# Will this change to a Trainium2 kernel pass its check?

The kernel runs 3 model parts in a row (vith, stable3, phimoe) on the 8 cores of one Trainium2 chip. It is written with Tile and Bass and kept as a source tree under src/, which a build step joins into one file. The check builds it, runs it in the instruction-level simulator with the race detector on, and compares the outputs with a reference. The source before the change passes.

## The change

~~~diff
--- a/src/common/norm.py
+++ b/src/common/norm.py
@@ -4,9 +4,13 @@
     for i in quarters:
         op = k.dve.bn_stats(k.t.st[rows, n % 3, i, :], x[:, i * w : (i + 1) * w])
     return op
-def root(k, n, rows, last):
+def whole(k, n, x, rows):
+    for i, cols in enumerate((slice(0, 512), slice(512, 1024), slice(1024, 1280))):
+        op = k.dve.bn_stats(k.t.st[rows, n % 3, i, :], x[:, cols])
+    return op
+def root(k, n, rows, last, pieces=4):
     s, dve = k.s, k.dve
-    st, mv = k.t.st[rows, n % 3], k.t.mv[rows, n % 3]
+    st, mv = k.t.st[rows, n % 3, :pieces], k.t.mv[rows, n % 3]
     last.then_inc(s.n_st, 1)
     dve.wait_ge(s.n_st, n + 1)
     dve.bn_aggr(mv[:, 0:2], st[:]).then_inc(s.n_ag, 1)
--- a/src/vith/embed.py
+++ b/src/vith/embed.py
@@ -4,11 +4,14 @@
 from src.common.stream import N
 ROWS = slice(0, 128)
 def stats(k, t):
-    for name, quarters in (("x0a", range(2)), ("x0b", range(2, 4))) if t == 0 else ((f"x{t}", range(4)),):
+    for name in ("x0a", "x0b") if t == 0 else (f"x{t}",):
         n = N[name]
         k.dve.wait_ge(k.s.ld[n % 16], 16 * (n // 16 + 1))
-        last = norm.part(k, t, k.t.xs[:, t], ROWS, 1280, quarters)
-    norm.root(k, t, ROWS, last)
+        if t == 0:
+            last = norm.part(k, t, k.t.xs[:, t], ROWS, 1280, range(2 * n, 2 * n + 2))
+        else:
+            last = norm.whole(k, t, k.t.xs[:, t], ROWS)
+    norm.root(k, t, ROWS, last, 3 + (t == 0))
 def center(k, t, after_a):
     k.dve.wait_ge(k.s.a_full, after_a)
     norm.center(k, t, k.t.xs[:, t], ROWS, k.t.xn[:, t % 2])
--- a/src/vith/finish.py
+++ b/src/vith/finish.py
@@ -24,7 +24,7 @@
     rows = slice(32 * u, 32 * u + 32)
     k.dve.wait_ge(k.s.d_free, after_d)
     x, out = k.t.y0[rows, :], k.t.n1[rows, :]
-    norm.root(k, n, rows, norm.part(k, n, x, rows, 1280, range(4)))
+    norm.root(k, n, rows, norm.whole(k, n, x, rows), 3)
     norm.center(k, n, x, rows, out)
 def flip_group(k, n, g, d):
     s, T, u = k.s, k.t, GROUPS[g]
--- a/src/vith/order.py
+++ b/src/vith/order.py
@@ -25,12 +25,11 @@
     warm.start(k, 80)
     warm.table(k, FN.Exp)
     consts.make_sel(k)
-    for t in range(2):
-        embed.stats(k, t)
-    embed.center(k, 0, 0)
+    embed.stats(k, 0)
     prep.bias_columns(k)
     prep.to_float(k, 0, 20, N["b_a"], 1)
-    prep.scale_weights(k, k.act, "qk", range(8, 10), k.s.wsc)
+    embed.center(k, 0, 0)
+    embed.stats(k, 1)
     prep.scale_weights(k, k.dve, "qk", range(8), k.s.wsc)
     exchange.hello(k)
     embed.center(k, 1, 0)
@@ -47,6 +46,7 @@
     def columns(t, a):
         return qkv.columns(k, t, a, rows[t])
     a = flip(a)
+    prep.scale_weights(k, k.act, "qk", range(8, 10), k.s.wsc)
     a = bias = prep.bias_row(k, "qk", a)
     idle(k, a, 3)
     qkv.project(k, "qk", 0, a + 1, bias, js=range(5))
@@ -78,24 +78,26 @@
     for t in range(2):
         a = project(a)
     a = columns(4, a)
-    a = prep.bias_row(k, "v", a)
-    a = qkv.project(k, "v", 0, a, a)
     a = columns(5, a)
     out_proj.add_bias(k)
     return a, d
 def attention(k, a, d):
     cols, held = a, None
+    def ring(k, a):
+        return k.pa[a % 2], max(a - 1, cols)
     def value_rows(t, a):
-        return qkv.project(k, "v", t, a, 0, lambda k, a: (k.pa[a % 2], max(a - 1, cols)))
+        return qkv.project(k, "v", t, a, bias, ring)
     for i in range(2):
         d = attend.row_max(k, 0, i, d, cols)
+    a = bias = prep.bias_row(k, "v", a, ring)
+    a = value_rows(0, a)
+    d = scored = attend.row_max(k, 0, 2, d, cols)
     a = value_rows(1, a)
-    d = scored = attend.row_max(k, 0, 2, d, cols)
-    for i in range(2, 4):
-        a = value_rows(i, a)
     for n in range(4):
         if n < 3:
             d = attend.row_max(k, n + 1, 0, d, cols)
+        if n < 2:
+            a = value_rows((2, 5)[n], a)
         d = lifted = attend.lift_part(k, n, d, scored)
         if n < 3:
             d = attend.row_max(k, n + 1, 1, d, cols)
@@ -107,13 +109,13 @@
             if n == 2:
                 out_proj.send_mix(k, 0, d)
         else:
-            a = value_rows(4, a)
+            a = value_rows(3, a)
         if n < 3:
             d = scored = attend.row_max(k, n + 1, 2, d, cols)
         for j in range(1, 3):
             a = attend.weights(k, n, j, a, lifted)
             if n == 0 and j == 1:
-                a = value_rows(5, a)
+                a = value_rows(4, a)
         held = a
     warm.keep_d(k, d, k.t.qkT[:, 0, :512], 5)
     d = attend.values(k, 3, d, held)
--- a/src/vith/prep.py
+++ b/src/vith/prep.py
@@ -22,9 +22,9 @@
     lo, n = COLS["b_a"][0], N["b_a"]
     k.dve.wait_ge(k.s.ld[n % 16], 16 * (n // 16 + 1))
     k.dve.tensor_copy(k.t.bcol_a[:, :, 0], k.t.cols[:, lo : lo + 10])
-def bias_row(k, part, a):
+def bias_row(k, part, a, ring=deep):
     s, t, pe, act = k.s, k.t, k.pe, k.act
-    slot, free = deep(k, a)
+    slot, free = ring(k, a)
     n = 160 * len(part)
     for x in (*(f"w_{x}" for x in part), *(f"b_{x}" for x in part)):
         pe.wait_ge(s.ld[N[x] % 16], 16 * (N[x] // 16 + 1))
~~~

## Review

The change reorders scaling and bias work in src/vith/order.py. What order of instructions and counters does src/vith/order.py set before the change?

~~~text
$ cat -n src/vith/order.py | sed -n '1,80p'
1	from src.common import arena, consts, exchange, warm
2	from src.common.stream import N
3	from src.common.types import FN
4	from src.phimoe import load as phimoe_load
5	from src.phimoe import route
6	from src.stable3 import load as stable3_load
7	from src.stable3 import qkv as qkv3
8	from src.stable3 import weights
9	from src.vith import attend, embed, finish, load, mlp, norm2, out_proj, prep, qkv
10	from src.vith.config import GROUPS, HID, TILES
11	def idle(k, a, count):
12	    slot, free = arena.deep(k, a + 1)
13	    k.pe.wait_ge(k.s.a_free, free)
14	    for _ in range(count):
15	        k.pe.matmul(slot[:, 0, :], k.t.eye[:], k.t.xs[:, 0, :512], start=True, stop=True)
16	def front(k):
17	    load.first(k)
18	    load.second(k)
19	    stable3_load.small(k)
20	    phimoe_load.early(k)
21	    load.output(k)
22	    stable3_load.early(k)
23	    load.third(k)
24	    consts.make(k)
25	    warm.start(k, 80)
26	    warm.table(k, FN.Exp)
27	    consts.make_sel(k)
28	    for t in range(2):
29	        embed.stats(k, t)
30	    embed.center(k, 0, 0)
31	    prep.bias_columns(k)
32	    prep.to_float(k, 0, 20, N["b_a"], 1)
33	    prep.scale_weights(k, k.act, "qk", range(8, 10), k.s.wsc)
34	    prep.scale_weights(k, k.dve, "qk", range(8), k.s.wsc)
35	    exchange.hello(k)
36	    embed.center(k, 1, 0)
37	    for t in range(2, 4):
38	        embed.stats(k, t)
39	    a = d = 0
40	    flipped, rows = [], []
41	    def flip(a):
42	        flipped.append(embed.flip_tile(k, len(flipped), a))
43	        return flipped[-1]
44	    def project(a):
45	        rows.append(qkv.project(k, "qk", len(rows), a, max(bias, flipped[len(rows)])))
46	        return rows[-1]
47	    def columns(t, a):
48	        return qkv.columns(k, t, a, rows[t])
49	    a = flip(a)
50	    a = bias = prep.bias_row(k, "qk", a)
51	    idle(k, a, 3)
52	    qkv.project(k, "qk", 0, a + 1, bias, js=range(5))
53	    a = flip(a)
54	    a = qkv.project(k, "qk", 0, a, bias, js=range(5, 10))
55	    rows.append(a)
56	    embed.center(k, 2, flipped[0])
57	    embed.stats(k, 4)
58	    embed.center(k, 3, flipped[1])
59	    a = project(a)
60	    a = columns(0, a)
61	    a = flip(a)
62	    embed.stats(k, 5)
63	    embed.center(k, 4, flipped[2])
64	    a = columns(1, a)
65	    idle(k, a, 4)
66	    a = project(a)
67	    a = flip(a)
68	    embed.center(k, 5, flipped[3])
69	    prep.scale_weights(k, k.dve, "v", range(10), k.s.wsv)
70	    prep.to_float(k, 20, 45, N["b_down"], 2)
71	    weights.bias_columns(k)
72	    prep.to_float(k, 45, 117, N["b_p"], 3)
73	    a = columns(2, a)
74	    a = flip(a)
75	    a = project(a)
76	    a = flip(a)
77	    a = columns(3, a)
78	    for t in range(2):
79	        a = project(a)
80	    a = columns(4, a)
~~~

The front of src/vith/order.py runs scale_weights on k.act and k.dve, lines 33 and 34. How do lines 78 to 150 use the returned a and d for columns, bias_row, value rows and the ring?

~~~text
$ cat -n src/vith/order.py | sed -n '78,150p'
78	    for t in range(2):
79	        a = project(a)
80	    a = columns(4, a)
81	    a = prep.bias_row(k, "v", a)
82	    a = qkv.project(k, "v", 0, a, a)
83	    a = columns(5, a)
84	    out_proj.add_bias(k)
85	    return a, d
86	def attention(k, a, d):
87	    cols, held = a, None
88	    def value_rows(t, a):
89	        return qkv.project(k, "v", t, a, 0, lambda k, a: (k.pa[a % 2], max(a - 1, cols)))
90	    for i in range(2):
91	        d = attend.row_max(k, 0, i, d, cols)
92	    a = value_rows(1, a)
93	    d = scored = attend.row_max(k, 0, 2, d, cols)
94	    for i in range(2, 4):
95	        a = value_rows(i, a)
96	    for n in range(4):
97	        if n < 3:
98	            d = attend.row_max(k, n + 1, 0, d, cols)
99	        d = lifted = attend.lift_part(k, n, d, scored)
100	        if n < 3:
101	            d = attend.row_max(k, n + 1, 1, d, cols)
102	        else:
103	            warm.keep_d(k, d, k.t.qkT[:, 0, :512], 2)
104	        a = attend.weights(k, n, 0, a, lifted)
105	        if n:
106	            d = attend.values(k, n - 1, d, held)
107	            if n == 2:
108	                out_proj.send_mix(k, 0, d)
109	        else:
110	            a = value_rows(4, a)
111	        if n < 3:
112	            d = scored = attend.row_max(k, n + 1, 2, d, cols)
113	        for j in range(1, 3):
114	            a = attend.weights(k, n, j, a, lifted)
115	            if n == 0 and j == 1:
116	                a = value_rows(5, a)
117	        held = a
118	    warm.keep_d(k, d, k.t.qkT[:, 0, :512], 5)
119	    d = attend.values(k, 3, d, held)
120	    return a, d
121	def owner(k, a, d):
122	    out_proj.send_mix(k, 1, d)
123	    warm.keep_d(k, d, k.t.qkT[:, 0, :512], 8)
124	    weights.combine(k, 0)
125	    a, d = out_proj.flip_mix(k, a, d)
126	    warm.keep_d(k, d, k.t.qkT[:, 0, :512], 2)
127	    after = a, d
128	    for j in range(1, 4):
129	        weights.combine(k, j)
130	    for cols in (slice(0, 640), slice(640, 960), slice(960, 1280)):
131	        d = out_proj.project(k, cols, d, *after)
132	        last = norm2.part(k, 6, cols, d)
133	    phimoe_load.first(k, d)
134	    norm2.rows(k, 6, last)
135	    norm2.send_first(k, 6)
136	    a = weights.bias(k, a)
137	    a, d = norm2.columns(k, 6, a, d)
138	    norm2.send(k, a, d)
139	    norm2.add_bias(k, 6)
140	    some = k.t.raw3[:, 0, 0].rearrange("p j c -> p (j c)")[:, :512]
141	    warm.keep_d(k, d, some, 12)
142	    warm.table(k, FN.Gelu_apprx_tanh)
143	    for j in range(4, 6):
144	        weights.combine(k, j)
145	    a, d = norm2.first_columns(k, a, d)
146	    k.pe.wait_ge(k.s.a_free, a - 1)
147	    for _ in range(3):
148	        k.pe.matmul(k.pa[a % 2][:, 0, :], k.t.eye[:], some, start=True, stop=True)
149	    return a, d
150	def fold(k, g, d):
~~~

Lines 86 to 120 give cols, held and the value_rows ring. The diff issues value_rows(5) at n equal 1, after held was set at the end of n equal 0. Which counts do values, weights, lift_part and row_max wait on, and which v tiles does values read?

~~~text
$ cat -n src/vith/attend.py | sed -n '1,80p'
1	from src.common.flip import blocks
2	from src.common.softmax import exp_scores, lift, neg_max, weigh
3	from src.common.types import AX
4	def queries(n):
5	    return n % 2, n // 2, slice(n // 2 * 384, n // 2 * 384 + 384)
6	def row_max(k, n, i, d, after_a):
7	    T, ps = k.t, k.pd[d % 2]
8	    h, u, _ = queries(n)
9	    i += 3 * u
10	    k.pe.wait_ge(k.s.a_free, after_a)
11	    pieces = [(ps[:, x, :384], T.qkT[:, h, i * 128 : i * 128 + 128], T.qkT[:, 2 + h, x * 384 : x * 384 + 384], True, True) for x in range(2)]
12	    return neg_max(k, d, pieces, ps[:, :, :384], T.qk[:, i, h, 80:81], AX.XY)
13	def lift_part(k, n, d, after):
14	    T, out = k.t, blocks(k.pd[d % 2], 3, 128)
15	    h, u, cols = queries(n)
16	    rows = [T.qk[:, 3 * u + i, h, :] for i in range(3)]
17	    return lift(k, d, max(after, d - 1), out, rows, out.rearrange("p i n -> p (i n)"), T.qkT[:, h, cols])
18	def weights(k, n, j, a, after):
19	    T, ps = k.t, k.pa[a % 2]
20	    h, _, cols = queries(n)
21	    k.pe.wait_ge(k.s.d_free, after)
22	    pieces = [(ps[:, x, :384], T.qkT[:, 2 + h, j * 256 + x * 128 : j * 256 + x * 128 + 128], T.qkT[:, h, cols], True, True) for x in range(2)]
23	    return exp_scores(k, a, pieces, [(T.P[:, h, 2 * j : 2 * j + 2, cols], ps[:, :, :384])])
24	def values(k, n, d, after_a):
25	    s, T, pe = k.s, k.t, k.pe
26	    h, u, _ = queries(n)
27	    sums = k.pd[d % 2][:, 0, :243].rearrange("p (i e) -> p i e", e=81)
28	    pe.wait_ge(s.a_free, after_a)
29	    pe.wait_ge(s.d_free, max(d - 1, 0))
30	    for j in range(6):
31	        for i in range(3):
32	            lo = (3 * u + i) * 128
33	            op = pe.matmul(sums[:, i, :], T.P[:, h, j, lo : lo + 128], T.v[:, j, h, :], start=j == 0 and i == 0, stop=j == 5, skip_group_check=True)
34	    op.then_inc(s.d_full, 1)
35	    return weigh(k, d, n, sums, 3, T.mix[:, 3 * u : 3 * u + 3, h * 80 : h * 80 + 80])
~~~

What does qkv.project in src/vith/qkv.py write, and which engine and counts does it use with the ring and after arguments?

~~~text
$ cat -n src/vith/qkv.py | sed -n '1,80p'
1	from src.common.arena import deep
2	from src.common.flip import blocks
3	from src.vith.config import KT
4	from src.vith.prep import PARTS
5	def project(k, part, t, a, after_a, ring=deep, js=range(KT)):
6	    s, T, pe, act = k.s, k.t, k.pe, k.act
7	    slot, free = ring(k, a)
8	    out = slot[:, 0, : 160 * len(part)]
9	    if js[0] == 0:
10	        pe.wait_ge(s.a_free, max(free, after_a))
11	        pe.wait_ge(s.wsc if part == "qk" else s.wsv, 2 if part == "qk" else 1)
12	    for j in js:
13	        pe.matmul(out, T.hT[:, j, t * 128 : t * 128 + 128], T.w_qkv[:, PARTS[part], j], start=j == 0, stop=False)
14	    if js[-1] < KT - 1:
15	        return a
16	    pe.matmul(out, T.rows4[:], T.row_qkv[:, PARTS[part]].rearrange("p s n -> p (s n)"), start=False, stop=True).then_inc(s.a_full, 1)
17	    act.wait_ge(s.cst, 3)
18	    act.wait_ge(s.a_full, a + 1)
19	    heads = out.rearrange("p (h e) -> p h e", e=80)
20	    act.copy(T.qk[:, t, :, :80] if part == "qk" else T.v[:, t, :, :80], heads).then_inc(s.a_free, 1)
21	    return a + 1
22	def columns(k, t, a, after_a):
23	    s, T = k.s, k.t
24	    slot, free = deep(k, a)
25	    out = blocks(slot, 4, 128)
26	    k.pe.wait_ge(s.a_free, max(free, after_a))
27	    for i in range(4):
28	        op = k.pe.transpose(out[:, i, :], T.qk[:, t, i, :], T.eye[:])
29	    op.then_inc(s.a_full, 1)
30	    k.act.wait_ge(s.a_full, a + 1)
31	    k.act.copy(T.qkT[:, :, t * 128 : t * 128 + 128], out).then_inc(s.a_free, 1)
32	    return a + 1
~~~

values in src/vith/attend.py reads T.v for j 0 to 5 and waits a_free for held; project in src/vith/qkv.py writes T.v on act with one a_free increment. Hazard one: value_rows(5) comes after held. The lines read did not show the bodies imported in src/vith/attend.py line 2. Which engine and which counts do exp_scores, neg_max, lift and weigh in src/common/softmax.py use?

~~~text
$ cat -n src/common/softmax.py | sed -n '1,70p'
1	from src.common.types import FN, OP, SCALE
2	def multiply(k, pieces):
3	    for out, lhsT, rhs, start, stop in pieces:
4	        op = k.pe.matmul(out, lhsT, rhs, start=start, stop=stop)
5	    return op
6	def neg_max(k, d, pieces, scores, out, axis):
7	    s = k.s
8	    k.pe.wait_ge(s.d_free, max(d - 1, 0))
9	    multiply(k, pieces).then_inc(s.d_full, 1)
10	    k.dve.wait_ge(s.d_full, d + 1)
11	    k.dve.tensor_reduce(out, scores, axis, OP.max, negate=True).then_inc(s.d_free, 1)
12	    return d + 1
13	def lift(k, d, after, blocks, sources, moved, out):
14	    s = k.s
15	    k.pe.wait_ge(s.d_free, after)
16	    for i, src in enumerate(sources):
17	        op = k.pe.transpose(blocks[:, i, :], src, k.t.eye[:])
18	    op.then_inc(s.d_full, 1)
19	    k.dve.wait_ge(s.d_full, d + 1)
20	    k.dve.tensor_copy(out, moved).then_inc(s.d_free, 1)
21	    return d + 1
22	def exp_scores(k, a, pieces, moves):
23	    s = k.s
24	    k.pe.wait_ge(s.a_free, max(a - 1, 0))
25	    multiply(k, pieces).then_inc(s.a_full, 1)
26	    k.act.wait_ge(s.a_full, a + 1)
27	    for out, scores in moves:
28	        op = k.act.activation(out, scores, FN.Exp, scale=SCALE)
29	    op.then_inc(s.a_free, 1)
30	    return a + 1
31	def weigh(k, d, n, sums, count, out):
32	    s, dve = k.s, k.dve
33	    r = k.t.rcp[:, n % 2, :count]
34	    dve.wait_ge(s.d_full, d + 1)
35	    dve.reciprocal(r, sums[:, :, 80]).then_inc(s.rv, 1)
36	    dve.wait_ge(s.rv, n + 1)
37	    dve.tensor_tensor(out, sums[:, :, :80], r.unsqueeze(2).to_broadcast([128, count, 80]), OP.mult).then_inc(s.d_free, 1)
38	    return d + 1
~~~

exp_scores in src/common/softmax.py line 24 waits a_free for a minus 1, and lift and neg_max wait d_free from dve; hazard one therefore lacks a wait in these lines. The change also moves scale_weights and bias_row calls in src/vith/order.py. Hazards two and three: wsc increments on two engines, a bias row that takes its slot from another ring. What do these bodies in src/vith/prep.py wait on?

~~~text
$ cat -n src/vith/prep.py | sed -n '1,60p'
1	from src.common.arena import deep
2	from src.common.consts import COLS, col
3	from src.common.stream import N
4	from src.common.types import FN, OP
5	PARTS = {"qk": slice(0, 2), "v": slice(2, 3)}
6	def to_float(k, lo, hi, last, count):
7	    for i in range(max(last - 15, 0), last + 1) if count > 1 else (N["g_a"], N["b_a"]):
8	        k.dve.wait_ge(k.s.ld[i % 16], 16 * (i // 16 + 1))
9	    k.dve.tensor_copy(k.t.colf[:, lo:hi], k.t.cols[:, lo:hi]).then_inc(k.s.colf, 1)
10	def scale_weights(k, eng, part, js, sem):
11	    for n in part:
12	        eng.wait_ge(k.s.ld[N[f"w_{n}"] % 16], 16 * (N[f"w_{n}"] // 16 + 1))
13	    eng.wait_ge(k.s.colf, 1)
14	    for j in js:
15	        out, raw = (x[:, PARTS[part], j] for x in (k.t.w_qkv, k.t.w_raw))
16	        if eng is k.act:
17	            op = eng.activation(out, raw, FN.Copy, scale=col(k, "g_a", j))
18	        else:
19	            op = eng.tensor_scalar(out, raw, col(k, "g_a", j), None, OP.mult)
20	    op.then_inc(sem, 1)
21	def bias_columns(k):
22	    lo, n = COLS["b_a"][0], N["b_a"]
23	    k.dve.wait_ge(k.s.ld[n % 16], 16 * (n // 16 + 1))
24	    k.dve.tensor_copy(k.t.bcol_a[:, :, 0], k.t.cols[:, lo : lo + 10])
25	def bias_row(k, part, a):
26	    s, t, pe, act = k.s, k.t, k.pe, k.act
27	    slot, free = deep(k, a)
28	    n = 160 * len(part)
29	    for x in (*(f"w_{x}" for x in part), *(f"b_{x}" for x in part)):
30	        pe.wait_ge(s.ld[N[x] % 16], 16 * (N[x] // 16 + 1))
31	    pe.wait_ge(s.colf, 1)
32	    pe.wait_ge(s.a_free, free)
33	    for j in range(10):
34	        rows = slice(32 * (j % 4), 32 * (j % 4) + 32)
35	        pe.matmul(slot[rows, 0, :n], t.bcol_a[:, j, :], t.w_raw[:, PARTS[part], j], start=j < 4, stop=j > 5 and j != 8)
36	    b = t.b_qkv[:, PARTS[part]].rearrange("p s n -> p (s n)")
37	    pe.matmul(slot[:32, 0, :n], t.eye[:1, :32], b, start=False, stop=True).then_inc(s.a_full, 1)
38	    act.wait_ge(s.a_full, a + 1)
39	    act.copy(t.row_qkv[:, PARTS[part]].rearrange("p s n -> p (s n)"), slot[:, 0, :n]).then_inc(s.a_free, 1)
40	    return a + 1
~~~

Hazard four is slot sharing. What do the slots and deep in src/common/arena.py hold?

~~~text
$ cat -n src/common/arena.py | sed -n '1,60p'
1	from concourse import mybir
2	from src.common.consts import TENSORS as CONSTS
3	from src.phimoe.plan import TENSORS as PHIMOE
4	from src.stable3.plan import TENSORS as STABLE3
5	from src.vith.plan import TENSORS as VITH
6	BASE, END = 16640, 229344
7	TABLE = {**CONSTS, **VITH, **STABLE3, **PHIMOE}
8	def size(shape, dtype):
9	    n = mybir.dt.size(dtype)
10	    for d in shape[1:]:
11	        n *= d
12	    return n
13	def check_plan():
14	    rows = [(o, o + size(sh, dt), a, b, n) for n, (o, sh, dt, a, b) in TABLE.items()]
15	    for i, (lo, hi, a, b, n) in enumerate(rows):
16	        assert lo % 32 == 0 and BASE + hi <= END, (n, lo, hi)
17	        for lo2, hi2, a2, b2, m in rows[:i]:
18	            assert hi <= lo2 or hi2 <= lo or b < a2 or b2 < a, f"{n} {lo}-{hi} phases {a}-{b} and {m} {lo2}-{hi2} phases {a2}-{b2}"
19	def place(k):
20	    check_plan()
21	    nc = k.nc
22	    k.close.enter_context(nc.sbuf_tensor("arena", [128, END - BASE], mybir.dt.uint8))
23	    k.t = type("Tensors", (), {})()
24	    for name, (offset, shape, dtype, _, _) in TABLE.items():
25	        setattr(k.t, name, nc.alloc_sbuf_tensor_at(name, list(shape), dtype, offset=BASE + offset))
26	    k.pa, k.pd = ([nc.alloc_psum_tensor(f"{r}{i}", [128, 2, 512], mybir.dt.float32) for i in range(2)] for r in ("pa", "pd"))
27	def deep(k, a):
28	    return (k.pa[0], k.pd[0], k.pa[1], k.pd[1])[a % 4], max(a - 3, 0)
~~~

The lines read did not show whether Tile adds its own ordering between act and pe on T.v, which would close hazard one. Where does src/ open critical sections, tile contexts or pools?

~~~text
$ grep -rnE 'critical|TileContext|tile_pool|\.tile\(|sections|alloc_' src
src/schedule.py:2:from src.common.sections import finished, marked
src/schedule.py:27:    with tc.tile_critical(name="vith", done=done):
src/schedule.py:35:    with tc.tile_critical(name="first", done=done):
src/schedule.py:43:    with tc.tile_critical(name="second", done=done):
src/common/arena.py:25:        setattr(k.t, name, nc.alloc_sbuf_tensor_at(name, list(shape), dtype, offset=BASE + offset))
src/common/arena.py:26:    k.pa, k.pd = ([nc.alloc_psum_tensor(f"{r}{i}", [128, 2, 512], mybir.dt.float32) for i in range(2)] for r in ("pa", "pd"))
src/common/kernel.py:9:    k.s = SimpleNamespace(**{n: tc.alloc_semaphore(n) for n in NAMES})
src/common/kernel.py:10:    k.s.ld = [tc.alloc_semaphore(f"ld{i}") for i in range(16)]
~~~

The grep pointed to three tile_critical blocks in src/schedule.py lines 27 to 43. Which parts of the vith kernel run inside one block?

~~~text
$ cat -n src/schedule.py | sed -n '1,60p'
1	from src.common.exchange import GAIN, PAIR_GAIN, SENT
2	from src.common.sections import finished, marked
3	from src.common.types import BF
4	from src.phimoe import further
5	from src.phimoe import order as phimoe
6	from src.stable3 import order as stable3
7	from src.vith import order as vith
8	def settle(k):
9	    s, pool = k.s, k.pool
10	    vith_sends = (s.t_mix, 2), (s.t_h2, 3), (s.t_n, 2), (s.t_p0, 2), (s.t_p1, 2), (s.t_p2, 2)
11	    other_sends = (s.t_q0, 4), (s.t_q1, 4), (s.t_h, 1), (s.t_m, 1), (s.t_y, 9), (s.t_cr, 3), (s.hello, 1)
12	    for sem, n in vith_sends + other_sends:
13	        pool.wait_ge(sem, SENT * n)
14	def store(k, out, src):
15	    k.nc.sync.dma_start(out=out, in_=src, cond=k.pid == 0)
16	def store_rows(k, out, rows, c):
17	    store(k, *(x.rearrange("(a b c) n -> b a (c n)", b=16, c=c) for x in (out, rows[:, :])))
18	def store_group(k, y0, u):
19	    store_rows(k, k.outs[0][256 * u : 256 * u + 256, :], y0[u], 4)
20	    k.tc.no_sync_barrier()
21	def run(k):
22	    tc, nc, s, outs = k.tc, k.nc, k.s, k.outs
23	    y0 = [nc.dram_tensor(f"y0_{u}", [256, 1280], BF, addr_space="Shared") for u in range(3)]
24	    y1 = [nc.dram_tensor(f"y1_{g}", [256, 2560], BF, addr_space="Shared") for g in range(2)]
25	    y2 = [nc.dram_tensor(f"y2_{i}", [128, 2048], BF, addr_space="Shared") for i in range(2)]
26	    done = {(s.r_y01, PAIR_GAIN): [y0[1][:, :]]}
27	    with tc.tile_critical(name="vith", done=done):
28	        a, d = vith.front(k)
29	        a, d = vith.attention(k, a, d)
30	        a, d = vith.owner(k, a, d)
31	        a, d = vith.mlp_groups(k, a, d, y0[1])
32	        done |= marked(k, "vith", s.mark_v)
33	    store_group(k, y0, 1)
34	    done = {(s.r_y00, PAIR_GAIN): [y0[0][:, :]], (s.r_y02, PAIR_GAIN): [y0[2][:, :]]}
35	    with tc.tile_critical(name="first", done=done):
36	        a, d = stable3.first(k, a, d, y0)
37	        done |= marked(k, "first", s.mark_f)
38	    for u in (2, 0):
39	        store_group(k, y0, u)
40	    done = {(s.r_y10, PAIR_GAIN): [y1[0][:, :]], (s.r_y11, PAIR_GAIN): [y1[1][:, :]]}
41	    done |= {(s.r_y20, PAIR_GAIN): [y2[0][:, :]], (s.r_y21, PAIR_GAIN): [y2[1][:, :]]}
42	    done |= {(s.r_in2, 4 * GAIN): [y1[0][:, :]], (s.t_m, SENT): [y1[1][:, :]]}
43	    with tc.tile_critical(name="second", done=done):
44	        a, d = stable3.second(k, a, d, y1[0])
45	        a, d = phimoe.first_pass(k, a, d, y1[1])
46	        a, d = phimoe.output(k, a, d, y2)
47	        settle(k)
48	        done |= finished(k, "second", a, d)
49	    for g in range(2):
50	        store_rows(k, outs[1][256 * g : 256 * g + 256, :], y1[g], 2)
51	    for i in range(2):
52	        store_rows(k, outs[2][128 * i : 128 * i + 128, :], y2[i], 2)
53	    (count,) = nc.values_load_multi_w_load_instructions(
54	        k.t.count[0:1, 0:1], min_val=0, max_val=256, skip_runtime_bounds_check_because="a count of 256 tokens", bass_reorder=False
55	    )[1]
56	    further.passes(k, count, y2, outs[2])
57	    k.close.close()
~~~

The lines read did not show how tile_critical treats engines within its body, which decides hazard one. Which lines of docs describe tile_critical?

~~~text
$ grep -rnE 'tile_critical|critical section|inside (a|the) critical' docs
(library or docs, not printed)
~~~

The grep points to docs/trainium-docs/programming-models/02-tile.md line 118: from one instruction of a critical body to another, Tile puts in no wait of its own; schedule.py line 27 puts front and attention there. Hazard five: bias_row reads w_raw later. Which tiles share its bytes in src/vith/plan.py?

~~~text
$ cat -n src/vith/plan.py | sed -n '1,60p'
1	from src.common.types import BF, F32
2	TENSORS = {
3	    "b_qkv": (2848, (1, 3, 160), BF, 0, 0),
4	    "row_qkv": (3808, (128, 3, 160), BF, 0, 0),
5	    "bcol_a": (4768, (128, 10, 32), BF, 0, 0),
6	    "hT": (16384, (128, 10, 768), BF, 0, 0),
7	    "xn": (31744, (128, 2, 1280), BF, 0, 0),
8	    "w_raw": (44544, (128, 3, 10, 160), BF, 0, 0),
9	    "w_qkv": (54144, (128, 3, 10, 160), BF, 0, 0),
10	    "xs": (190336, (128, 6, 1280), BF, 0, 0),
11	    "qk": (36864, (128, 6, 4, 128), BF, 0, 1),
12	    "v": (63744, (128, 6, 2, 81), BF, 0, 1),
13	    "qkT": (65696, (128, 4, 768), BF, 0, 1),
14	    "P": (16384, (128, 2, 6, 768), BF, 1, 1),
15	    "w_o": (75776, (128, 10, 1280), BF, 0, 2),
16	    "w_up": (139776, (128, 10, 640), BF, 0, 4),
17	    "w_down": (152576, (128, 5, 1280), BF, 0, 4),
18	    "own": (165376, (96, 1280), BF, 0, 2),
19	    "b_o": (205696, (96, 1280), BF, 0, 2),
20	    "b_down": (208256, (96, 1280), BF, 0, 3),
21	    "xo": (190336, (96, 1280), F32, 1, 2),
22	    "got": (167936, (96, 8, 160), BF, 1, 2),
23	    "mix": (170496, (128, 6, 160), BF, 1, 2),
24	    "mT": (172416, (128, 10, 96), BF, 2, 2),
25	    "h2": (174336, (96, 1280), BF, 2, 2),
26	    "h2T": (176896, (128, 3, 10, 2, 16), BF, 2, 4),
27	    "x1": (178816, (96, 1280), F32, 2, 6),
28	    "all2": (16384, (128, 3, 8, 10, 2, 16), BF, 2, 4),
29	    "h2r": (183936, (128, 2, 1280), BF, 2, 3),
30	    "hid0": (50944, (128, 5, 256), BF, 3, 4),
31	    "hid1": (53504, (128, 5, 256), BF, 3, 4),
32	    "part0": (56064, (128, 1280), BF, 3, 4),
33	    "part1": (58624, (128, 1280), BF, 3, 6),
34	    "part2": (61184, (128, 1280), BF, 3, 6),
35	    "inbox": (64256, (128, 2, 2, 1280), BF, 3, 6),
36	    "y0": (183936, (96, 1280), BF, 4, 8),
37	    "n1": (186496, (96, 1280), BF, 4, 5),
38	    "nT": (189056, (128, 2, 10, 32), BF, 3, 6),
39	}
40	FIRST = ["x0a", "x0b", "x1", "w_q", "w_k", "b_q", "b_k", "x2", "x3", "x4", "x5", "w_v", "b_v", "g_a", "b_a"]
41	SECOND = [f"own{t}" for t in range(6)] + ["g_m", "b_m", "b_up", "b_o", "b_down"]
42	W_O = ["w_o0", "w_o1"]
43	THIRD = ["w_up", "w_down"]
~~~

P (16384, phase 1) overlays hT by plan.py lines 6 and 14; weights for n equal 0 and 1 write token columns 0 to 383, after value_rows 0 to 2 on pe. The lines read leave the overwrite of phase 0 tiles open. Which tiles of the stable3 plan in src/ have offsets and phases that could follow in the bytes of w_raw?

~~~text
$ grep -rnE '": \([0-9]+, \(' src/stable3/plan.py
3:    "row3": (9856, (128, 2, 480), BF, 2, 7),
4:    "bcol": (11776, (128, 20, 32), BF, 0, 2),
5:    "cs": (15616, (128, 4, 20), BF, 0, 7),
6:    "sn": (15776, (128, 4, 20), BF, 0, 7),
7:    "angles": (15936, (128, 2, 4, 10), BF, 0, 7),
8:    "raw3": (101376, (128, 3, 2, 10, 320), BF, 0, 3),
9:    "w3": (31744, (128, 10, 3, 320), BF, 2, 7),
10:    "tmp3": (195456, (128, 2, 960), F32, 2, 3),
11:    "alln": (190336, (128, 2, 8, 10, 32), BF, 4, 6),
12:    "hn": (200576, (128, 10, 512), BF, 4, 7),
13:    "w_o3": (16384, (128, 3, 2560), BF, 5, 7),
14:    "P3a0": (162816, (128, 2, 384), BF, 5, 7),
15:    "P3a1": (55040, (128, 2, 384), BF, 5, 7),
16:    "P3b0": (56576, (128, 2, 512), BF, 5, 7),
17:    "P3b1": (186496, (128, 2, 512), BF, 6, 7),
18:    "qkT3": (133120, (128, 8, 512), BF, 5, 7),
19:    "qk3": (141312, (128, 4, 8, 128), BF, 5, 7),
20:    "v3": (149504, (128, 4, 4, 81), BF, 5, 7),
21:    "part3": (152576, (128, 2, 2560), BF, 6, 7),
22:    "y1": (178816, (96, 2560), BF, 7, 9),
23:    "y1b": (20480, (96, 2560), BF, 8, 9),
24:    "mix3": (4768, (128, 4, 384), BF, 4, 7),
25:    "inbox3": (165376, (128, 2, 2560), BF, 5, 9),
26:    "mT3": (175616, (128, 2, 3, 128), BF, 5, 7),
27:    "rot": (210816, (128, 2, 8, 20), F32, 5, 7),
28:    "turn": (2848, (128, 2, 8, 20), F32, 5, 7),
~~~

w3 lies at 31744 plus 10 by 3 by 320 by 2, which ends at 50944. Hazard one weighs most: does the check report the unordered access to T.v tile 5?

## Verdict

1. The change moves value_rows(5) from n=0 to n=1, before values(0), while held is still set at the end of n=0 (order.py 104 to 117).
2. Before, value_rows(5) stood ahead of held = a, so the a_free wait in values (attend.py 28) covered its act.copy into T.v (qkv.py 20).
3. Now that copy raises a_free to held + 1. weights(1, 0) enters with a = held + 1 and waits for a - 1 = held (softmax.py 24); values(0) waits for held. lift and neg_max wait d_free, raised by dve there. PE reads T.v[:, 5] (attend.py 30 to 33) with nothing ordering the ACT write. Both instructions stand in the same critical body (schedule.py 27), so Tile puts in no wait from the one to the other.
4. P overlays hT (plan.py 6, 14). Tiles 0 to 2 are projected on PE before the weights of n=0 and n=1 overwrite those columns, and 3 to 5 before n=2: closed.
5. bias_row("v") waits for cols; value_rows waits for bias, so slot and row_qkv are ordered. It reads w_raw from 44544 + 6400 = 50944, where w3 ends: closed against w3; hid0 and hid1 share those bytes, but only from phase 3 (plan.py 30, 31).
6. wsc still receives two increments before wait 2.
7. By the copy's short length the data likely arrive in time, so the race detector, not a bad read, is the likely report.

Forecast: data race.

## The check

~~~text
tile_stack_vith_stable3_phimoe.py: 45 modules, 1801 lines
E   concourse.bass_interp.WorkerRaceCondition: Worker process crashed during simulation: 1 (exit code 1), 2 (exit code 1), 3 (exit code 1), 4 (exit code 1), 5 (exit code 1), 6 (exit code 1), 7 (exit code 1), 8 (exit code 1)
E   Worker 1 raised bass_rust.RaceCondition: Single-core race (core 0)
E   READ(timed_kernel/v_118) without proper synchronization with prior op WRITE(timed_kernel/v_118) which is Activation instruction #40, but this READ is only synchronized with Activation instructions through #39.
E   Prior Instruction I-992 : ACT TensorCopy wait:S[a_full]>=29 out=[dt.bfloat16@timed_kernel/v_118_set+810:[[972, 128], [81, 2], [1, 80]]] in=[dt.float32@pa0_set:[[1024, 128], [1, 160]]]  update:S[a_free]++1 layer=timed_kernel
E   Current Instruction I-1028 :  PE Matmult out=[dt.float32@pd0_set:[[1024, 128], [1, 81]]] in=[dt.bfloat16@timed_kernel/v_118_set+810:[[972, 128], [1, 81]], dt.bfloat16@timed_kernel/P_120_set+3840:[[9216, 128], [1, 128]]] start_tensor_calc=False stop_tensor_calc=True tile_size=(128, 128) tile_position=(0, 0)  layer=timed_kernel
E   Prior WRITE AP: PhysicalAccessPattern(ap=[[972, 128], [81, 2], [1, 80]], offset=810, dtype=dt.bfloat16, dynamic_ap_info=None, memref='timed_kernel/v_118', memsetref='timed_kernel/v_118_set', shape_register=None, bass_ap=None)
E   Current READ AP: PhysicalAccessPattern(ap=[[972, 128], [1, 81]], offset=810, dtype=dt.bfloat16, dynamic_ap_info=None, memref='timed_kernel/v_118', memsetref='timed_kernel/v_118_set', shape_register=None, bass_ap=None)
E   Shadow view of prior WRITE:435
E   Shadow view of current READ:450
E   Prior Instruction Traceback:
E     File "test_sim_stack_vith_stable3_phimoe.py", line 1161, in test_tile_stack_vith_stable3_phimoe
E       _rtest()
E     File "test_sim_stack_vith_stable3_phimoe.py", line 867, in test_tile_stack_vith_stable3_phimoe
E       _ret = tile_stack_vith_stable3_phimoe_kernel(tc, ins, outs)
E     File "src/main.py:13, in tile_stack_vith_stable3_phimoe_kernel
E       schedule__run(common_kernel__open_kernel(tc, ins, outs))
E     File "src/schedule.py:29, in schedule__run
E       a, d = vith_order__attention(k, a, d)
E     File "src/vith/order.py:100, in vith_order__attention
E       a = value_rows((2, 5)[n], a)
E     File "src/vith/order.py:89, in value_rows
E       return vith_qkv__project(k, "v", t, a, bias, ring)
E     File "src/vith/qkv.py:20, in vith_qkv__project
E       act.copy(T.qk[:, t, :, :80] if part == "qk" else T.v[:, t, :, :80], heads).then_inc(s.a_free, 1)
E   Current Instruction Traceback:
E     File "test_sim_stack_vith_stable3_phimoe.py", line 1161, in test_tile_stack_vith_stable3_phimoe
E       _rtest()
E     File "test_sim_stack_vith_stable3_phimoe.py", line 867, in test_tile_stack_vith_stable3_phimoe
E       _ret = tile_stack_vith_stable3_phimoe_kernel(tc, ins, outs)
E     File "src/main.py:13, in tile_stack_vith_stable3_phimoe_kernel
E       schedule__run(common_kernel__open_kernel(tc, ins, outs))
E     File "src/schedule.py:29, in schedule__run
E       a, d = vith_order__attention(k, a, d)
E     File "src/vith/order.py:108, in vith_order__attention
E       d = vith_attend__values(k, n - 1, d, held)
E     File "src/vith/attend.py:33, in vith_attend__values
E       op = pe.matmul(sums[:, i, :], T.P[:, h, j, lo : lo + 128], T.v[:, j, h, :], start=j == 0 and i == 0, stop=j == 5, skip_group_check=True)
E   caused by RuntimeError: in instruction I-1028: OpDebugInfo(OpDebugInfoData { op_name: None, tensorizer_id: None, filename: Some("tile_stack_vith_stable3_phimoe.py"), lineno: Some(1136), bass_funcname: Some("vith_attend__values"), kernel_name: Some("test_tile_stack_vith_stable3_phimoe:timed_kernel"), 
E   (The other workers' errors are in this exception's `raised`, and on stderr.)
1 failed
~~~

## Finding the cause

The check reports a RaceCondition: the PE read of v at offset 810, tile 5, is synchronised with Activation only through #39, while the write is #40. What do lines 86 to 122 of the changed src/vith/order.py now hold around line 100 and held?

~~~text
$ cat -n src/vith/order.py | sed -n '84,123p'
84	def attention(k, a, d):
85	    cols, held = a, None
86	    def ring(k, a):
87	        return k.pa[a % 2], max(a - 1, cols)
88	    def value_rows(t, a):
89	        return qkv.project(k, "v", t, a, bias, ring)
90	    for i in range(2):
91	        d = attend.row_max(k, 0, i, d, cols)
92	    a = bias = prep.bias_row(k, "v", a, ring)
93	    a = value_rows(0, a)
94	    d = scored = attend.row_max(k, 0, 2, d, cols)
95	    a = value_rows(1, a)
96	    for n in range(4):
97	        if n < 3:
98	            d = attend.row_max(k, n + 1, 0, d, cols)
99	        if n < 2:
100	            a = value_rows((2, 5)[n], a)
101	        d = lifted = attend.lift_part(k, n, d, scored)
102	        if n < 3:
103	            d = attend.row_max(k, n + 1, 1, d, cols)
104	        else:
105	            warm.keep_d(k, d, k.t.qkT[:, 0, :512], 2)
106	        a = attend.weights(k, n, 0, a, lifted)
107	        if n:
108	            d = attend.values(k, n - 1, d, held)
109	            if n == 2:
110	                out_proj.send_mix(k, 0, d)
111	        else:
112	            a = value_rows(3, a)
113	        if n < 3:
114	            d = scored = attend.row_max(k, n + 1, 2, d, cols)
115	        for j in range(1, 3):
116	            a = attend.weights(k, n, j, a, lifted)
117	            if n == 0 and j == 1:
118	                a = value_rows(4, a)
119	        held = a
120	    warm.keep_d(k, d, k.t.qkT[:, 0, :512], 5)
121	    d = attend.values(k, 3, d, held)
122	    return a, d
123	def owner(k, a, d):
~~~

Line 119 of src/vith/order.py still sets held at the end of each n; line 100 issues value_rows(5) at n=1 after that, and line 108 passes the old held to values. The patch raises held with the count that value_rows returns. Does the check then pass, or does another message follow?

The race detector names the matmul of attend.py line 33 reading T.v at offset 810 (j = 5), and the ACT copy of qkv.py line 20, Activation #40, that writes it. The change moved value_rows(5) to n=1, line 100 of order.py, so its copy raises a_free to held + 1, where held was set at line 119 at the end of n=0. weights(1, 0) at line 106 enters with a = held + 1 and waits for a - 1 = held (softmax.py line 24); values(0) at line 108 waits for that same held. PE is thus ordered only through ACT #39. Setting held again from the return of value_rows at line 100 makes values(0) wait for the copy.

~~~diff
--- a/src/vith/order.py
+++ b/src/vith/order.py
@@ -97,7 +97,7 @@
         if n < 3:
             d = attend.row_max(k, n + 1, 0, d, cols)
         if n < 2:
-            a = value_rows((2, 5)[n], a)
+            a = held = value_rows((2, 5)[n], a)
         d = lifted = attend.lift_part(k, n, d, scored)
         if n < 3:
             d = attend.row_max(k, n + 1, 1, d, cols)
~~~

The check likely passes: values(0) waits for the copy of tile 5, and the copy stands on ACT ahead of the exponentials of weights(1, 0), so the wait closes no cycle. The remaining risk is the weighting of the unequal statistic pieces, which no line read settles.

~~~text
tile_stack_vith_stable3_phimoe.py: 45 modules, 1801 lines
Relative error of output 0 in the simulator: 3.505e-03
Relative error of output 1 in the simulator: 5.006e-03
Relative error of output 2 in the simulator: 6.035e-03
1 passed
~~~

## Why

In src/vith/order.py the change moves value_rows(5) to n=1, but values(0) still receives held from the end of n=0. The ACT copy into T.v tile 5 (src/vith/qkv.py line 20) brings a_free to held + 1, while values(0) and the preceding weights(1, 0) each wait on PE for held. The race detector reported a RaceCondition: the matmul at src/vith/attend.py line 33 read T.v at offset 810, synchronized with Activation through #39, while the copy was #40. With held set again from the return of value_rows at line 100, and no other edit, the check passed.

In these versions, values(0) raced when its held count stopped one short of the a_free increment of tile 5's copy, and the check passed when held included that increment.

Read before the verdict: src/vith/order.py:1-80, src/vith/order.py:78-150, src/vith/attend.py:1-80, src/vith/qkv.py:1-80, src/common/softmax.py:1-70, src/vith/prep.py:1-60, src/common/arena.py:1-60, src/schedule.py:1-60, src/vith/plan.py:1-60.
